# Will this change to a Trainium2 kernel pass its check?

The kernel runs 3 model parts in a row (loftr, citri, dsdec) on the 8 cores of one Trainium2 chip. It is written with Tile and Bass and kept as a source tree under src/, which a build step joins into one file. The check builds it, runs it in the instruction-level simulator with the race detector on, and compares the outputs with a reference. The source before the change passes.

## The change

~~~diff
--- a/src/citri/conv.py
+++ b/src/citri/conv.py
@@ -21,7 +21,7 @@
         at += m
     ready = (((k.pool, n.pool + 2),), ((k.pool, n.pool + 3), (k.dve, n.dve + 1)))
     return n._replace(dve=n.dve + 1, pool=n.pool + 5), ready
-def run(k, n, ready, half):
+def run(k, n, ready):
     nc, a = k.nc, k.a
     for s, b in enumerate(ORDER):
         for sem, value in ready[s // 4] if s % 4 == 0 else ():
@@ -31,8 +31,6 @@
         if s in (2, 5, 7):
             ins.then_inc(k.pe, 1)
             n = n._replace(pe=n.pe + 1)
-        if s == 4:
-            n = half(n)
     return n
 def parts(a, i):
     out, at, m = [], 0, (3, 3, 2)[i]
--- a/src/citri/gate.py
+++ b/src/citri/gate.py
@@ -26,7 +26,7 @@
     return n._replace(pe=n.pe + 1)
 def gather(k):
     exchange.broadcast(k.tc, (k.a.e2r[:], k.a.e2s[:], exchange.GATHER))
-def excite(k, n):
+def excite(k, n, more):
     nc, a = k.nc, k.a
     nc.vector.tensor_reduce(a.sq[:, 0:1], a.e2r[:, :, SQ], AX.X, OP.add).then_inc(k.dve, 1)
     nc.scalar.wait_ge(k.dve, n.dve + 1)
@@ -35,19 +35,20 @@
     for h in range(2):
         out = a.x3f[:].rearrange("p b (q h c) -> p h b q c", q=4, h=2)[:, h]
         nc.vector.tensor_tensor(out, parts[:, h, 0], parts[:, 1 - h, 1], OP.add).then_inc(k.dve, 1)
+    n, act = more(n._replace(act=n.act + 1, dve=n.dve + 3)), n.act + 1
     stream.wait(nc.tensor, k, WEX)
-    nc.tensor.wait_ge(k.act, n.act + 1)
+    nc.tensor.wait_ge(k.act, act)
     for o in range(8):
         ins = nc.tensor.matmul(a.f32(4)[:, o:o + 1], a.wex[:, o * 128:o * 128 + 128], a.sqb[:], start=True, stop=True)
     ins.then_inc(k.pe, 1)
     nc.vector.wait_ge(k.pe, n.pe + 1)
     nc.vector.tensor_tensor(a.gl[:, 1, :], a.f32(4)[:, 0:8], a.vc2[:, VEC["b_ex"]:VEC["b_ex"] + 8], OP.add).then_inc(k.dve, 1)
-    nc.scalar.wait_ge(k.dve, n.dve + 4)
+    nc.scalar.wait_ge(k.dve, n.dve + 1)
     nc.scalar.activation(out=a.gl[:, 1, :], in_=a.gl[:, 1, :], func=AF.Tanh, scale=0.5).then_inc(k.act, 1)
     nc.scalar.preload_act_table_set("natural_log_exp_and_others")
-    nc.vector.wait_ge(k.act, n.act + 2)
+    nc.vector.wait_ge(k.act, n.act + 1)
     nc.vector.scalar_tensor_tensor(a.gl[:, 2, :], a.gl[:, 1, :], 1.0, a.gl[:, 0, :], OP.add, OP.mult).then_inc(k.dve, 1)
-    return n._replace(pe=n.pe + 1, act=n.act + 2, dve=n.dve + 5)
+    return n._replace(pe=n.pe + 1, act=n.act + 1, dve=n.dve + 2)
 def forward(k, n):
     nc, a = k.nc, k.a
     x = a.e2r[:, :, X].rearrange("p r (b c) -> p b r c", b=4)
--- a/src/citri/norm.py
+++ b/src/citri/norm.py
@@ -1,26 +1,27 @@
 from src.citri import conv
 from src.citri.config import ORDER, VEC
 from src.common import consts, norms
-def run(k, n, pe, wait, filled, more):
+def run(k, n, pe, fill):
     nc, a = k.nc, k.a
     for i, (engine, copy, sem) in enumerate(((nc.scalar, nc.scalar.copy, k.act), (nc.vector, nc.vector.tensor_copy, k.dve), (nc.scalar, nc.scalar.copy, k.act))):
         engine.wait_ge(k.pe, pe - 2 + i)
         for src, b, c, m in conv.parts(a, i):
             copy(a.ub[:, b, c], src).then_inc(sem, 1)
-    n = n._replace(act=n.act + 4, dve=n.dve + 2)
-    consts.warm(k, 2, 8)
-    nc.tensor.wait_ge(k.act, n.act)
-    nc.tensor.wait_ge(k.dve, n.dve)
+    n = u = n._replace(act=n.act + 4, dve=n.dve + 2)
+    n = fill(0, n)
+    nc.tensor.wait_ge(k.act, u.act)
+    nc.tensor.wait_ge(k.dve, u.dve)
     n = norms.mean(k, n, a.ones10[:], 2, 128, [a.ub[:, b, :] for b in range(8)], a.mu2[:])
-    n = wait(n)
-    consts.warm(k, 6, 6)
+    n = fill(1, n)
     spans = (slice(0, 3), slice(3, 6), slice(6, 8))
     n = norms.center(k, n, [(src, a.c2[:, b, c], a.mu2[:, c], m) for i in range(3) for src, b, c, m in conv.parts(a, i)],
                      [(a.c2[:, s, :], a.c2q[:, s, :], 2 * i + 2) for i, s in enumerate(spans)])
-    n = filled(n)
-    n = norms.deviation(k, n, a.ones10[:], 3, 128, [(a.c2q[:, b, :], n.act - 2 + b // 3) for b in range(8)], a.eps[:, 1:2], a.rs3[:])
-    n = more(n)
-    return norms.scale(k, n, a.c2, a.rs3[:], a.h3, 128, a.vc2, [VEC["g_a"] + b for b in ORDER])
+    squares = n.act
+    n = fill(2, n)
+    n = norms.deviation(k, n, a.ones10[:], 3, 128, [(a.c2q[:, b, :], squares - 2 + b // 3) for b in range(8)], a.eps[:, 1:2], a.rs3[:])
+    act = n.act
+    n = fill(3, n)
+    return norms.scale(k, n, act, a.c2, a.rs3[:], a.h3, 128, a.vc2, [VEC["g_a"] + b for b in ORDER])
 def bias(k, n):
     k.nc.vector.wait_ge(k.act, n.act)
     bias = k.a.vc2[:, VEC["b_a"]:VEC["b_a"] + 8].rearrange("p (h q) -> p q h", h=2)
--- a/src/citri/plan.py
+++ b/src/citri/plan.py
@@ -1,8 +1,8 @@
 WUP, WDOWN, WSQ, WEX = 5, 7, 8, 16
 DENSE = (
-    "ones10 vc2 diag wup wdown wsq vr3 vc3 csb cs turn ub mu2 c2 c2q rs3 gb2 hid2 pat qs qpad whose "
+    "ones10 vc2 diag wup wdown wsq vr3 vc3 csb cs turn ub mu2 c2 c2q rs3 pat qs qpad whose "
 )
 PAIR = (
-    "ident brow pat y0o gb2 h3p hid2 vc2 wup wdown wsq ysb psend wgate wuk wukT lat3 lat4 rot wkv wex "
+    "brow pat y0o gb2 h3 h3p hid2 vc2 wup wdown wsq ysb psend wgate latT2 lat3 lat4 rot wkv wex "
 )
 
--- a/src/common/norms.py
+++ b/src/common/norms.py
@@ -25,9 +25,9 @@
     nc.scalar.wait_ge(k.act, n.act + 1)
     nc.scalar.activation(out=rstd, in_=rstd, func=AF.Exp, scale=-0.5).then_inc(k.act, 1)
     return n._replace(pe=n.pe + 1, act=n.act + 2)
-def scale(k, n, c, rstd, out, width, vectors, gains):
+def scale(k, n, act, c, rstd, out, width, vectors, gains):
     nc = k.nc
-    nc.vector.wait_ge(k.act, n.act)
+    nc.vector.wait_ge(k.act, act)
     for b, g in enumerate(gains):
         nc.vector.scalar_tensor_tensor(out[:, b, 0:width], c[:, b, :], vectors[:, g:g + 1], rstd, OP.mult, OP.mult).then_inc(k.dve, 1)
     return n._replace(dve=n.dve + len(gains))
--- a/src/dsdec/cache.py
+++ b/src/dsdec/cache.py
@@ -1,13 +1,14 @@
 from src.common import stream
 from src.dsdec.plan import LAT, ROT, WUK
 from src.common import transposes
-def keys(k, n, bank):
-    nc, a = k.nc, k.a
-    stream.wait(nc.tensor, k, WUK)
-    transposes.turn(k, bank, ((a.wuk[:, c, h, :], h * 512 + c * 128) for h in range(2) for c in range(4))).then_inc(k.pe, 1)
-    nc.vector.wait_ge(k.pe, n.pe + 1)
-    nc.vector.tensor_copy(a.wukT[:].rearrange("p h c -> p (h c)"), a.bf(bank)).then_inc(k.dve, 1)
-    return n._replace(pe=n.pe + 1, dve=n.dve + 1)
+def turn_keys(k, n, bank):
+    stream.wait(k.nc.tensor, k, WUK)
+    transposes.turn(k, bank, ((k.a.wuk[:, c, h, :], h * 512 + c * 128) for h in range(2) for c in range(4))).then_inc(k.pe, 1)
+    return n._replace(pe=n.pe + 1)
+def copy_keys(k, n, bank, pe):
+    k.nc.vector.wait_ge(k.pe, pe)
+    k.nc.vector.tensor_copy(k.a.wukT[:].rearrange("p h c -> p (h c)"), k.a.bf(bank)).then_inc(k.dve, 1)
+    return n._replace(dve=n.dve + 1)
 def turned(k, n, first, banks):
     for i, (*pair, act, dve) in enumerate(banks):
         for h in range(2):
--- a/src/dsdec/plan.py
+++ b/src/dsdec/plan.py
@@ -1,6 +1,6 @@
 LAT, WUK, WQ, ROT, WUV, WO, WGATE, WUP, WDOWN = (4, 10, 11, 13, 14, 17), 9, 12, 15, 18, 22, 23, 24, 25
 GATE = (
-    "ident ones5 eps e2r sq sqb vc2 gl wex x3f x3 x3q xg vc3 r3 r3c ones10 wq3 wkv qn qr turn wukT rot rotT lat3 lat4 lat5 latT3 latT4 latT5 wuv0 wuv1 wuv2 wdown hid2 precv yT y0o y1T "
+    "ident ones5 eps e2r sq sqb vc2 gl wex wuk x3f x3 x3q xg vc3 r3 r3c ones10 wq3 wkv qn qr turn wukT rot rotT lat3 lat4 lat5 latT3 latT4 latT5 wuv0 wuv1 wuv2 wdown hid2 precv yT y0o y1T "
 )
 ATTEND = (
     "ones5 ident eps qall qpad kvall latn lsq newg lrs vc3 krt turn latT0 latT1 latT2 latT3 latT4 latT5 rotT newT P smx sown snew dg PT whose pn PTn lat0 lat1 lat2 lat3 lat4 lat5 ctxT wuv0 wuv1 wuv2 "
--- a/src/loftr/mlp.py
+++ b/src/loftr/mlp.py
@@ -21,7 +21,7 @@
     n = filled(n)
     n = norms.deviation(k, n, a.ones5[:], 0, NP, [(a.c1q[:, b, :], n.act - 1 + b // 2) for b in range(4)], a.eps[:, 0:1], a.rs2[:])
     consts.warm(k, 1, 16)
-    return norms.scale(k, n, a.c1, a.rs2[:], a.h2, NP, a.vc1, [VEC["g_m"] + b for b in range(4)])
+    return norms.scale(k, n, n.act, a.c1, a.rs2[:], a.h2, NP, a.vc1, [VEC["g_m"] + b for b in range(4)])
 def bias(k, n):
     k.nc.vector.wait_ge(k.act, n.act)
     k.nc.vector.tensor_copy(k.a.h2[:, :, NP:NP + 1], k.a.vc1[:, VEC["b_m"]:VEC["b_m"] + 4].unsqueeze(2)).then_inc(k.dve, 1)
--- a/src/loftr/out.py
+++ b/src/loftr/out.py
@@ -1,17 +1,19 @@
 from src.citri.config import OWN_IN
 from src.common import transposes
 C = (150, 32)
-PIECES = ((OWN_IN[0], 3, 0, 0), (C, 4, 0, 0), (OWN_IN[1], 4, 512, 32))
+PIECES = ((OWN_IN[0], 4, 0, 0), (C, 5, 0, 0), (OWN_IN[1], 5, 512, 32))
 def turn(k, n):
-    for (first, m), bank, at, _ in PIECES:
+    for i, ((first, m), bank, at, _) in enumerate(PIECES):
         ins = transposes.turn(k, bank, ((k.a.y0c[:, b, first:first + m], at + b * 128) for b in range(4)))
-    ins.then_inc(k.pe, 1)
-    return n._replace(pe=n.pe + 1)
-def copy(k, n, pe, mark):
-    k.nc.vector.wait_ge(k.pe, pe)
-    for i, ((_, m), bank, at, row) in enumerate(PIECES):
-        k.nc.vector.tensor_copy(k.a.y0r[row:row + m, min(i, 1), :], k.a.bf(bank)[:m, at:at + 512]).then_inc(mark, 1)
-    return n
+        if i != 1:
+            ins.then_inc(k.pe, 1)
+    return n._replace(pe=n.pe + 2)
+def copy(k, n, pe, pieces):
+    for i in pieces:
+        (_, m), bank, at, row = PIECES[i]
+        k.nc.scalar.wait_ge(k.pe, pe - 1 + min(i, 1))
+        k.nc.scalar.copy(k.a.y0r[row:row + m, min(i, 1), :], k.a.bf(bank)[:m, at:at + 512]).then_inc(k.act, 1)
+    return n._replace(act=n.act + len(pieces))
 def stored(k, every, out):
     own = [(out[first:first + n, :], k.a.y0r[row:row + n, t, :]) for first, n, row, t in ((96, 116, 0, 0), (0, 12, 32, 1), (1024, 32, 0, 1))]
     return own + [(out[first:last, :], every[first:last, :]) for first, last in ((212, 1024), (12, 96), (1056, 1280))]
--- a/src/loftr/plan.py
+++ b/src/loftr/plan.py
@@ -4,6 +4,6 @@
     "csb "
 )
 DENSE = (
-    "ident e0 eps edge lat0 lat1 lat2 latT0 latT1 latT2 wuk wq3 sall sn sd qT neg mixT x brow wo x1b ones5 mu1 c1 c1q rs2 h2 gb1 vc1 wmup hid1 wmdown y0c y0o "
+    "ident e0 eps edge lat0 lat1 lat2 latT0 latT1 wuk wq3 sall sn sd qT neg mixT x brow wo x1b ones5 mu1 c1 c1q rs2 h2 gb1 vc1 wmup hid1 wmdown y0c y0o "
 )
 
--- a/src/schedule.py
+++ b/src/schedule.py
@@ -43,7 +43,7 @@
     return wait, lambda n: cache.copied(k, n, b, (bank,), before[0], alone=True)
 def second(k, n):
     a = k.a
-    with section(k, "dense", "01234567", plan1.DENSE + plan2.DENSE, ("h3", 1, "h3"), ("y0r", 3, "y0r")):
+    with section(k, "dense", "01234567", plan1.DENSE + plan2.DENSE, ("h3", 1, "h3"), ("y0r", 1, "y0r")):
         stream.behind(k, 1)
         n = vectors.columns(k, n)
         n = mlp.bias(k, n)
@@ -63,30 +63,41 @@
         stream.run(k, plan3.WUK, [load3.keys(k), *(load3.cache(k, b) for b in range(1, 3)), load3.queries(k)])
         down.bias(k)
         n, ready = conv.edges(k, n)
-        n = conv.run(k, n, ready, lambda n: out.copy(k, out.turn(k, n), n.pe + 1, k.mark.y0r))
+        n = conv.run(k, n, ready)
         c = n.pe
         n = vectors.blank(k, n)
-        pe, banks = [], ((6, 7, 0, 0),)
-        def more(n):
+        pe, one, two = [], ((4, 6, n.act + 5, 0),), []
+        def fill(i, n):
             pe.append(n.pe)
-            return cache.turned(k, n, 2, banks)
-        n = norm2.run(k, n, c, *between(k, 1, (4, 5, 0, 0)), more)
+            if i == 0:
+                return out.copy(k, out.turn(k, n), n.pe + 2, (0,))
+            if i == 1:
+                return cache.turned(k, n, 1, one)
+            if i == 2:
+                n = cache.copied(k, n, 1, one, pe[1], alone=True)
+                two.append((7, 4, 0, n.dve))
+                return n
+            k.nc.scalar.preload_act_table_set("gelu_apprx_tanh_and_others")
+            return out.copy(k, cache.turned(k, n, 2, two), pe[0] + 2, (1, 2))
+        n = norm2.run(k, n, c, fill)
         k.nc.vector.wait_ge(k.dve, n.dve)
         k.nc.vector.nop().then_inc(k.mark.h3, 1)
-        n, d = cache.copied(k, n, 2, banks, pe[0]), n.dve
-        n = u = up.run(k, n, True, d)
+        k.nc.scalar.wait_ge(k.act, n.act)
+        k.nc.scalar.nop().then_inc(k.mark.y0r, 1)
         close(k, n, "dense")
     k.tc.no_sync_barrier()
-    return n, [u.act - 3 + b for b in range(4)]
-def half(k, n, free):
-    with section(k, "pair", "0123", plan2.PAIR, ("gate", 3, "e2s", "45")):
+    return n, pe[3], two
+def half(k, n, pe, two):
+    with section(k, "pair", "01237", plan2.PAIR, ("gate", 3, "e2s", "45")):
         n = vectors.pad(k, n, k.a.wgate)
-        n = cache.keys(k, n, 4)
+        dve = n.dve
+        n = cache.copied(k, n, 2, two, pe)
+        n = up.run(k, n, True, dve)
         before = n.act
         stream.behind(k, 2)
         stream.run(k, plan3.LAT[3], [load3.cache(k, 3), load3.cache(k, 4), load3.rotary(k), load2.excite(k)])
         load3.latent(k)
-        n = up.run(k, n, False, free=free, between=down.rows(k, n, before))
+        n = up.run(k, n, False, free=[before - 3 + b for b in range(4)], between=down.rows(k, n, before))
         n = n._replace(pe=n.pe + 1)
         n = gate.sums(k, n, k.mark.gate)
         m, act = n, n.act
@@ -101,11 +112,12 @@
         stream.behind(k, 3)
         stream.run(k, plan3.LAT[5], load3.third(k))
         n = down.own(k, n, range(5))
-        n = gate.excite(k, n)
+        t = cache.turn_keys(k, n, 5)
+        n = gate.excite(k, t, lambda n: cache.copy_keys(k, n, 5, t.pe))
         n = w = down.own(k, n, range(5, 8))
         spots = ((2, 3, 0, 0),)
         n = cache.turned(k, n, 3, spots)
-        consts.warm(k, 5, 6)
+        consts.warm(k, 0, 6)
         n = gate.forward(k, n)
         n = f = query3.norm(k, n)
         n = c = cache.copied(k, n, 3, spots, w.pe, alone=True)
@@ -161,10 +173,10 @@
     n = first(k)
     state.gather(k)
     stream.release(k)
-    n, free = second(k, n)
+    n, *two = second(k, n)
     pair.norm(k)
     stream.release(k)
-    n = half(k, n, free)
+    n = half(k, n, *two)
     gate.gather(k)
     stream.release(k)
     pair.parts(k, n, lambda arm: rows.arm_sends(k, arm, out.places(k, k.y0), k.far.y0, k.sent.y0), k.y0[:, :], a.y0r[:])
~~~

## Review

The diff moves the copies of latent block 2 and the own up pass from the section dense to pair of src/schedule.py, moves the y0r copies within dense, and changes banks, tiles and marks. This read of the file around those hunks asks in which order the calls of second and half stand, which banks each names, and what follows the excite call with its bank 5 and the warm call on bank 0.

~~~text
$ cat -n src/schedule.py | sed -n '30,109p'
30	        n = query.project(k, n)
31	        n = load2.taps(k, n)
32	        n = load2.columns(k, n)
33	        n = load.columns(k, n)
34	        n = consts.means(k, n)
35	        n = state.blank(k, n)
36	        close(k, n, "state")
37	    return n
38	def between(k, b, bank):
39	    before = []
40	    def wait(n):
41	        before.append(n.pe)
42	        return cache.turned(k, n, b, (bank,))
43	    return wait, lambda n: cache.copied(k, n, b, (bank,), before[0], alone=True)
44	def second(k, n):
45	    a = k.a
46	    with section(k, "dense", "01234567", plan1.DENSE + plan2.DENSE, ("h3", 1, "h3"), ("y0r", 3, "y0r")):
47	        stream.behind(k, 1)
48	        n = vectors.columns(k, n)
49	        n = mlp.bias(k, n)
50	        n = norm2.bias(k, n)
51	        n = conv.diagonals(k, n, range(8))
52	        n = down.begin(k, n)
53	        stream.run(k, plan1.WMUP, [*load.weights(k, "w_mup", "w_mdown"), load3.cache(k, 0)])
54	        consts.warm(k, 5, 30)
55	        n = state.total(k, n)
56	        n = query.mix(k, n)
57	        n = o = oproj.run(k, n)
58	        n = mlp.norm(k, n, *between(k, 0, (3, 4, 0, 0)))
59	        n = mlp.up(k, n)
60	        n = vectors.turn(k, n)
61	        n = mlp.down(k, n)
62	        stream.run(k, plan2.WUP, load2.second(k, o.pe))
63	        stream.run(k, plan3.WUK, [load3.keys(k), *(load3.cache(k, b) for b in range(1, 3)), load3.queries(k)])
64	        down.bias(k)
65	        n, ready = conv.edges(k, n)
66	        n = conv.run(k, n, ready, lambda n: out.copy(k, out.turn(k, n), n.pe + 1, k.mark.y0r))
67	        c = n.pe
68	        n = vectors.blank(k, n)
69	        pe, banks = [], ((6, 7, 0, 0),)
70	        def more(n):
71	            pe.append(n.pe)
72	            return cache.turned(k, n, 2, banks)
73	        n = norm2.run(k, n, c, *between(k, 1, (4, 5, 0, 0)), more)
74	        k.nc.vector.wait_ge(k.dve, n.dve)
75	        k.nc.vector.nop().then_inc(k.mark.h3, 1)
76	        n, d = cache.copied(k, n, 2, banks, pe[0]), n.dve
77	        n = u = up.run(k, n, True, d)
78	        close(k, n, "dense")
79	    k.tc.no_sync_barrier()
80	    return n, [u.act - 3 + b for b in range(4)]
81	def half(k, n, free):
82	    with section(k, "pair", "0123", plan2.PAIR, ("gate", 3, "e2s", "45")):
83	        n = vectors.pad(k, n, k.a.wgate)
84	        n = cache.keys(k, n, 4)
85	        before = n.act
86	        stream.behind(k, 2)
87	        stream.run(k, plan3.LAT[3], [load3.cache(k, 3), load3.cache(k, 4), load3.rotary(k), load2.excite(k)])
88	        load3.latent(k)
89	        n = up.run(k, n, False, free=free, between=down.rows(k, n, before))
90	        n = n._replace(pe=n.pe + 1)
91	        n = gate.sums(k, n, k.mark.gate)
92	        m, act = n, n.act
93	        n = down.partial(k, n, range(1), act)
94	        n = gate.squeeze(k, n, k.mark.gate)
95	        n = down.partial(k, n, range(1, 8), act)
96	        close(k, n, "pair")
97	    return n
98	def third(k, n):
99	    a = k.a
100	    with section(k, "gate", "01234567", plan3.GATE, ("kvs", 1, "kvs"), ("qs", 2, "qs"), ("y1r", 1, "y1r")):
101	        stream.behind(k, 3)
102	        stream.run(k, plan3.LAT[5], load3.third(k))
103	        n = down.own(k, n, range(5))
104	        n = gate.excite(k, n)
105	        n = w = down.own(k, n, range(5, 8))
106	        spots = ((2, 3, 0, 0),)
107	        n = cache.turned(k, n, 3, spots)
108	        consts.warm(k, 5, 6)
109	        n = gate.forward(k, n)
~~~

Lines 44 to 109 showed the order: in the old text the copies of block 2 and up.run with True ran in dense, keys on bank 4 in pair, and warm on bank 5 after down.own. They did not show what the bank string and the marks do. This search for section, close, f32, bf and mark asks where the section and the banks are defined.

~~~text
$ grep -rnE 'def (section|close|f32|bf|warm|behind|wait|turn|turned|copied|mean|center|deviation|partial|own|rows|run|partial|sums|squeeze|pad|blank|edges|release|no_sync)\(|k\.mark\b|mark=|psum' src
src/citri/down.py:16:def rows(k, n, act):
src/citri/down.py:37:def partial(k, n, blocks, act):
src/citri/down.py:48:def own(k, n, blocks):
src/citri/norm.py:4:def run(k, n, pe, wait, filled, more):
src/citri/gate.py:8:def sums(k, n, mark):
src/citri/gate.py:18:def squeeze(k, n, mark):
src/citri/conv.py:11:def edges(k, n):
src/citri/conv.py:24:def run(k, n, ready, half):
src/citri/up.py:7:def run(k, n, own, dve=0, free=(), between=None):
src/citri/out.py:1:def turn(k, n, dve, mark):
src/citri/pair.py:6:        exchange.to_partner(k, ((k.mark.h3, 1),), k.a.h3p[:], k.a.h3[:], k.pair.h3, k.pair.credit)
src/citri/pair.py:7:        k.nc.gpsimd.nop().then_inc(k.mark.pair, 1)
src/citri/pair.py:12:        k.nc.gpsimd.nop().then_inc(k.mark.parts, 1)
src/schedule.py:29:        n = kv.state(k, n, k.mark.state)
src/schedule.py:40:    def wait(n):
src/schedule.py:66:        n = conv.run(k, n, ready, lambda n: out.copy(k, out.turn(k, n), n.pe + 1, k.mark.y0r))
src/schedule.py:75:        k.nc.vector.nop().then_inc(k.mark.h3, 1)
src/schedule.py:91:        n = gate.sums(k, n, k.mark.gate)
src/schedule.py:94:        n = gate.squeeze(k, n, k.mark.gate)
src/schedule.py:113:        n = query3.project(k, n, f, (k.dve, c.dve), k.mark.kvs)
src/schedule.py:114:        n = query3.absorb(k, n, k.mark.qs)
src/schedule.py:115:        k.nc.tensor.wait_ge(k.mark.qs, 2)
src/schedule.py:120:        n = out2.turn(k, n, g.dve, k.mark.y1r)
src/schedule.py:155:        n = context.mix(k, n, k.mark.mixs)
src/schedule.py:159:def run(k):
src/schedule.py:176:        k.nc.gpsimd.nop().then_inc(k.mark.rows1, 1)
src/schedule.py:181:        n = oproj3.oproj(k, n, k.mark.os)
src/schedule.py:185:        rows.landed(k, k.y0, k.far.y0, 3, k.mark.y0)
src/schedule.py:193:        n = mlp3.gate(k, n, k.mark.hid3)
src/schedule.py:197:        rows.landed(k, k.y1, k.far.y1, 2, k.mark.y1)
src/common/arena.py:98:        self.bank = [nc.alloc_psum_tensor(f"bank{i}", [128, 512], F32) for i in range(BANKS)]
src/common/arena.py:101:    def f32(self, i):
src/common/arena.py:103:    def bf(self, i):
src/common/sections.py:2:def section(k, name, banks, names, *ready):
src/common/sections.py:3:    done = {(getattr(k.fin, name), CLOSERS): k.a.pick(names, banks)} | {(getattr(k.mark, m), value): k.a.pick(*what) for m, value, *what in ready}
src/common/sections.py:6:    return k.tc.tile_critical(name=mark, done={(getattr(k.mark, mark), 1): list(tensors)})
src/common/sections.py:7:def close(k, n, name):
src/common/stream.py:2:def run(k, first, loads):
src/common/stream.py:12:def wait(engine, k, i):
src/common/stream.py:14:def release(k):
(64 lines in all)
~~~

The search pointed to src/citri/down.py, lines 16, 37 and 48, for rows, partial and own. The section machinery is in src/common/sections.py and the PSUM banks start at src/common/arena.py line 98. Around the moved keys turn on bank 5 and the moved warm on bank 0 stands down.own: which banks does it write, who reads them, and with which waits?

~~~text
$ cat -n src/citri/down.py | sed -n '1,75p'
1	from src.citri.config import NEXT, SUM, VEC
2	from src.citri.pair import HALF
3	from src.citri.plan import WDOWN
4	from src.common import stream
5	from src.common.gemm import block, product
6	from src.common.ops import AF, OP
7	W, BANK = 14, 5
8	def begin(k, n):
9	    a = k.a
10	    k.nc.gpsimd.memset(a.pat[:, 0:6], 1.0).then_inc(k.pool, 1)
11	    k.nc.gpsimd.memset(a.pat[:, 6:7], 128.0).then_inc(k.pool, 1)
12	    k.nc.gpsimd.memset(a.pat[:, 7:14], 0.0).then_inc(k.pool, 1)
13	    return n._replace(pool=n.pool + 3)
14	def bias(k):
15	    k.nc.sync.dma_start(out=k.a.brow[0:1, 0:2, :].rearrange("o i c -> o (i c)"), in_=k.ins["citri_b_down0"].rearrange("(o c) -> o c", o=1)).then_inc(k.small.bdown, 16)
16	def rows(k, n, act):
17	    nc, a = k.nc, k.a
18	    out = [a.f32(BANK)[:, o * W:o * W + W] for o in range(8)]
19	    def piece(i):
20	        nc.tensor.wait_ge(k.act, act + i + 1)
21	        for o in range(8):
22	            ins = nc.tensor.matmul(out[o], block(a.wdown, i, o), a.hid2[:, i, :, NEXT.start:SUM + 1:2], start=False, stop=i == 7, skip_group_check=True)
23	        return ins
24	    def between(o):
25	        if o == 0:
26	            stream.wait(nc.tensor, k, WDOWN)
27	            nc.tensor.wait_ge(k.small.bdown, 16)
28	            nc.tensor.wait_ge(k.act, act)
29	            for i in range(8):
30	                nc.tensor.matmul(out[i], a.brow[:, i // 4, i % 4 * 128:i % 4 * 128 + 128], a.pat[:], start=i == 0, stop=False, skip_group_check=True)
31	        elif o > 1:
32	            piece(o - 2)
33	        if o == 7:
34	            piece(6)
35	            piece(7).then_inc(k.pe, 1)
36	    return between
37	def partial(k, n, blocks, act):
38	    nc, a = k.nc, k.a
39	    for i, o in enumerate(blocks):
40	        out = a.f32(o % 4)[:, 0:128]
41	        if o >= 4:
42	            nc.tensor.wait_ge(k.act, act + o - 3)
43	        product(k, out, ((block(a.wdown, i, o), a.hid2[:, i, 1, 0:128]) for i in range(8))).then_inc(k.pe, 1)
44	        at = VEC["b_down"] + o
45	        nc.scalar.wait_ge(k.pe, n.pe + i + 1)
46	        nc.scalar.activation(out=a.psend[:, o, :], in_=out, func=AF.Identity, bias=a.vc2[:, at:at + 1]).then_inc(k.act, 1)
47	    return n._replace(pe=n.pe + len(blocks), act=n.act + len(blocks))
48	def own(k, n, blocks):
49	    for o in blocks:
50	        ins = product(k, k.a.f32(6 + o // 4)[:, o % 4 * 128:o % 4 * 128 + 128], ((block(k.a.wdown, i, o), k.a.hid2[:, i, 0, 0:128]) for i in range(8)))
51	        if o % 4 == 3:
52	            ins.then_inc(k.pe, 1)
53	            n = n._replace(pe=n.pe + 1)
54	    return n
55	def scaled(k, n, pe):
56	    for o in range(8):
57	        k.nc.scalar.wait_ge(k.pe, pe - 1 + o // 4)
58	        k.nc.scalar.mul(k.a.yT[:, o, :], k.a.f32(6 + o // 4)[:, o % 4 * 128:o % 4 * 128 + 128], k.a.gl[:, 2, o:o + 1]).then_inc(k.act, 1)
59	    return n._replace(act=n.act + 8)
60	def gated(k, n, act):
61	    nc, a = k.nc, k.a
62	    nc.vector.wait_ge(k.pair.parts, HALF)
63	    for o in range(8):
64	        nc.vector.scalar_tensor_tensor(a.y1T[:, o, :], a.precv[:, o, :], a.gl[:, 2, o:o + 1], a.y0o[:, o % 4, :], OP.mult, OP.add).then_inc(k.dve, 1)
65	    nc.vector.wait_ge(k.act, act)
66	    for h in range(2):
67	        s = slice(4 * h, 4 * h + 4)
68	        nc.vector.wait_ge(k.dve, n.dve + 4 * h + 4)
69	        nc.vector.tensor_tensor(a.y1T[:, s, :], a.y1T[:, s, :], a.yT[:, s, :], OP.add).then_inc(k.dve, 1)
70	    return n._replace(dve=n.dve + 10)
~~~

Lines 48 to 58 of src/citri/down.py showed own on bank 6 for blocks 0 to 3 and bank 7 for blocks 4 to 7, and lines 7 and 18 showed rows on bank 5; so neither bank 5 nor bank 0 belongs to own. The diff feeds new tuples such as (4, 6, n.act + 5, 0) to cache.turned. What do turned and copied wait for, on which engines, and what do their fields mean?

~~~text
$ cat -n src/dsdec/cache.py | sed -n '1,60p'
1	from src.common import stream
2	from src.dsdec.plan import LAT, ROT, WUK
3	from src.common import transposes
4	def keys(k, n, bank):
5	    nc, a = k.nc, k.a
6	    stream.wait(nc.tensor, k, WUK)
7	    transposes.turn(k, bank, ((a.wuk[:, c, h, :], h * 512 + c * 128) for h in range(2) for c in range(4))).then_inc(k.pe, 1)
8	    nc.vector.wait_ge(k.pe, n.pe + 1)
9	    nc.vector.tensor_copy(a.wukT[:].rearrange("p h c -> p (h c)"), a.bf(bank)).then_inc(k.dve, 1)
10	    return n._replace(pe=n.pe + 1, dve=n.dve + 1)
11	def turned(k, n, first, banks):
12	    for i, (*pair, act, dve) in enumerate(banks):
13	        for h in range(2):
14	            k.nc.tensor.wait_ge(*((k.dve, dve) if h else (k.act, act)))
15	            if h == 0:
16	                stream.wait(k.nc.tensor, k, LAT[first + i])
17	            cols = [slice(128 * (2 * h + c), 128 * (2 * h + c) + 128) for c in range(2)]
18	            transposes.turn(k, pair[h], ((k.a.lat[first + i][:, j, cols[c]], c * 512 + j * 128) for c in range(2) for j in range(4))).then_inc(k.pe, 1)
19	    return n._replace(pe=n.pe + 2 * len(banks))
20	def copied(k, n, first, banks, pe, alone=False):
21	    nc = k.nc
22	    act, dve = (nc.scalar, nc.scalar.copy, k.act), (nc.vector, nc.vector.tensor_copy, k.dve)
23	    for i, (*pair, _, _) in enumerate(banks):
24	        for h, (engine, copy, sem) in enumerate((dve if alone else act, dve)):
25	            engine.wait_ge(k.pe, pe + 2 * i + h + 1)
26	            copy(k.a.latT[first + i][:, 2 * h:2 * h + 2, :].rearrange("p c s -> p (c s)"), k.a.bf(pair[h])).then_inc(sem, 1)
27	    m = len(banks)
28	    return n._replace(act=n.act + (0 if alone else m), dve=n.dve + (2 * m if alone else m))
29	def latents(k, n, first, banks):
30	    banks = [(x, y, n.act + left, n.dve + left) for x, y, left in banks]
31	    return copied(k, turned(k, n, first, banks), first, banks, n.pe)
32	def rotary(k, n, banks):
33	    nc, a = k.nc, k.a
34	    stream.wait(nc.tensor, k, ROT)
35	    for i in range(3):
36	        bank = a.bf(banks[i])
37	        transposes.turn(k, banks[i], ((a.rot[:, 2 * i + b, j, :], b * 512 + j * 128) for b in range(2) for j in range(4))).then_inc(k.pe, 1)
38	        engine, copy, sem = ((nc.scalar, nc.scalar.copy, k.act) if i == 1 else (nc.vector, nc.vector.tensor_copy, k.dve))
39	        engine.wait_ge(k.pe, n.pe + i + 1)
40	        copy(a.rotT[:, 2 * i:2 * i + 2, :].rearrange("p b s -> p (b s)"), bank[0:64, :]).then_inc(sem, 1)
41	    return n._replace(pe=n.pe + 3, act=n.act + 1, dve=n.dve + 2)
~~~

Lines 11 to 28 of src/dsdec/cache.py showed that turned waits on act for its first bank and on dve for its second, and that copied with alone uses the vector engine and counts dve twice; the pe bases pe[1] and pe[3] fit. Open: sharing of banks across the early-ended dense section. How do section and close in src/common/sections.py take tiles and release them?

~~~text
$ grep -rnE . src/common/sections.py
1:CLOSERS = 4
2:def section(k, name, banks, names, *ready):
3:    done = {(getattr(k.fin, name), CLOSERS): k.a.pick(names, banks)} | {(getattr(k.mark, m), value): k.a.pick(*what) for m, value, *what in ready}
4:    return k.tc.tile_critical(name=name, done=done)
5:def solo(k, mark, *tensors):
6:    return k.tc.tile_critical(name=mark, done={(getattr(k.mark, mark), 1): list(tensors)})
7:def close(k, n, name):
8:    for engine, sem, count in ((k.nc.tensor, k.pe, n.pe), (k.nc.scalar, k.act, n.act), (k.nc.vector, k.dve, n.dve), (k.nc.gpsimd, k.pool, n.pool)):
9:        engine.wait_ge(sem, count)
10:        engine.nop().then_inc(getattr(k.fin, name), 1)
~~~

The diff lengthens the life of wuk to the section gate and of h3 to pair, so memory sharing is open as a hazard: where does src/common/arena.py place wuk?

~~~text
$ cat -n src/common/arena.py | sed -n '1,80p'
1	from src.common.ops import BF, F32
2	BASE, END = 16640, 229344
3	BANKS = 8
4	def lay(base, *items):
5	    out = {}
6	    for name, shape, dtype in items:
7	        size = 4 if dtype == F32 else 2
8	        for n in shape[1:]:
9	            size *= n
10	        out[name] = (base, shape, dtype)
11	        base += -(-size // 32) * 32
12	    return out, base
13	CONST = [
14	    ("ident", [128, 128], BF), ("ones5", [128, 128], BF), ("ones10", [128, 128], BF), ("ones11", [128, 128], BF),
15	    ("e0", [128, 182], BF), ("edge", [128, 4], F32), ("eps", [128, 4], F32), ("brow", [128, 4, 512], BF),
16	    ("vr1", [8, 128], BF), ("vr1b", [20, 128], BF), ("vc1", [128, 28], F32), ("vr2", [88, 128], BF), ("vr2b", [57, 128], BF), ("vc2", [128, 145], F32),
17	    ("vr3", [36, 128], BF), ("vc3", [128, 36], F32), ("turn", [64, 64], BF),
18	    ("whose", [96, 2, 6], BF), ("cs", [64, 2], F32), ("csb", [64, 2], BF),
19	]
20	ACT1 = [
21	    ("x", [128, 2, 512], BF), ("xh", [128, 2, 512], BF), ("st1", [128, 2, 6], F32), ("mv1", [128, 2, 2], F32), ("rs1", [128, 2], F32),
22	    ("hT", [128, 4, 182], BF), ("neg", [128, 2, 512], F32), ("ek", [128, 2, 512], BF), ("kk", [128, 2, 512], BF), ("vv", [128, 2, 4, 129], BF),
23	    ("ssend", [128, 4, 65], BF), ("sall", [128, 8, 260], BF), ("sn", [128, 4, 128], BF), ("sd", [128, 4, 128], BF),
24	    ("qT", [128, 4, 182], BF), ("mixT", [128, 4, 182], BF), ("x1b", [128, 4, 182], BF), ("c1", [128, 4, 182], BF), ("c1q", [128, 4, 182], BF),
25	    ("mu1", [128, 182], F32), ("rs2", [128, 182], F32), ("h2", [128, 4, 183], BF), ("gb1", [128, 8], F32), ("hid1", [128, 8, 182], BF),
26	]
27	KEEP = [("y0c", [128, 4, 182], BF), ("y0o", [128, 4, 128], BF), ("y0r", [128, 2, 512], BF)]
28	ACT2 = [
29	    ("ub", [128, 8, 128], BF), ("c2", [128, 8, 128], BF), ("c2q", [128, 8, 128], BF), ("mu2", [128, 128], F32), ("rs3", [128, 128], F32),
30	    ("h3", [128, 8, 129], BF), ("gb2", [128, 8], F32), ("h3p", [128, 8, 129], BF),
31	    ("hid2", [128, 8, 2, 132], BF), ("pat", [128, 14], BF), ("precv", [128, 8, 128], BF), ("yT", [128, 8, 128], BF), ("ysb", [128, 8], BF),
32	    ("e2s", [128, 121], BF), ("e2r", [128, 8, 121], BF), ("sq", [128, 4], F32), ("sqb", [128, 1], BF), ("gl", [128, 3, 8], F32),
33	    ("y1T", [128, 8, 128], BF), ("y1r", [128, 1024], BF),
34	]
35	ACT3 = [
36	    ("x3f", [128, 8, 48], F32), ("x3", [128, 8, 48], BF), ("x3q", [128, 8, 48], BF), ("xg", [128, 16, 48], BF), ("r3", [128, 48], F32), ("r3c", [48, 1], F32),
37	    ("qn", [128, 2, 48], BF), ("qr", [64, 2, 48], BF), ("qs", [128, 8, 10, 6], BF), ("qall", [128, 8, 10, 6], BF), ("qpad", [128, 5, 6, 32], BF),
38	    ("kvs", [48, 72], BF), ("kvall", [6, 8, 72], BF), ("latn", [6, 512], BF), ("lsq", [128, 24], BF), ("newg", [128, 4, 6], F32), ("lrs", [128, 6], F32), ("krt", [64, 6], BF),
39	    ("newT", [128, 5, 6], BF), ("P", [96, 2, 512], BF), ("smx", [96, 2, 6], F32), ("sown", [96, 2, 3], F32), ("snew", [96, 2], F32), ("dg", [96, 2, 96], BF), ("PT", [128, 2, 4, 96], BF), ("pn", [96, 2, 6], BF), ("PTn", [6, 2, 96], BF), ("ctxT", [128, 4, 96], BF),
40	    ("y2T", [128, 16, 48], BF), *((f"y2r{q}", [48, 512], BF) for q in range(4)), ("rotT", [64, 6, 512], BF),
41	]
42	PSEND = [("psend", [128, 8, 128], BF)]
43	ACT3B = [
44	    ("mixs", [128, 16, 6], BF), ("mixall", [128, 8, 96], BF), ("os", [128, 2, 48], BF), ("oall", [128, 8, 96], BF),
45	    ("xn", [128, 16, 48], F32), ("xnq", [128, 16, 48], BF), ("xg2", [128, 16, 48], BF), ("r4", [128, 48], F32),
46	    ("gt", [128, 3, 48], F32), ("tt", [128, 3, 48], F32), ("ut", [128, 3, 48], F32), ("hid3", [128, 3, 48], BF), ("fs", [128, 96], BF),
47	]
48	W1 = [("wk", [128, 4, 512], BF), ("wv", [128, 4, 512], BF), ("wq", [128, 4, 512], BF), ("wo", [128, 4, 512], BF)]
49	W1B = [("wdown", [128, 8, 1024], BF)]
50	W1C = [("wupg", [128, 16, 384], BF)]
51	W2 = [("wmup", [128, 4, 1024], BF), ("wmdown", [128, 8, 512], BF)]
52	W2B = [("wgate", [128, 16, 384], BF), ("hidall", [128, 8, 144], BF), ("fall", [128, 8, 96], BF)]
53	W3 = [("wup", [128, 8, 1024], BF)]
54	W3B = [(f"wuv{b}", [128, 2048], BF) for b in range(4)]
55	W4 = [(f"latT{b}", [128, 4, 512], BF) for b in range(3)]
56	DIAG = [("diag", [128, 8, 11, 128], BF)]
57	DIAGB = [*((f"latT{b}", [128, 4, 512], BF) for b in range(3, 6)), ("wo3", [128, 16, 256], BF)]
58	LATE = [("wdown3", [128, 24, 256], BF)]
59	OWN = [("wq3", [128, 16, 384], BF), ("wsq", [128, 8, 128], BF), ("wex", [128, 1024], BF), *((f"lat{b}", [128, 4, 512], BF) for b in range(6)),
60	       ("rot", [128, 6, 4, 64], BF),
61	       ("wkv", [128, 16, 72], BF), ("wuk", [128, 4, 2, 128], BF), ("wukT", [128, 2, 512], BF)]
62	def plan():
63	    spots, marks = {}, {}
64	    def put(mark, base, items, room=None):
65	        got, end = lay(base, *items)
66	        assert room is None or end <= base + room, (mark, end - base, room)
67	        spots.update(got)
68	        marks[mark] = end
69	        return end
70	    a = put("const", BASE, CONST)
71	    b = max(put("act1", a, ACT1), put("act3", a, ACT3))
72	    c = put("keep", b, KEEP)
73	    d = put("act2", c, ACT2)
74	    put("psend", spots["c2"][0], PSEND, 2048)
75	    put("act3b", c, ACT3B, 12832)
76	    e = put("w1", d, W1)
77	    put("w1b", d, W1B, e - d)
78	    put("w1c", d, W1C, e - d)
79	    f = put("w2", e, W2)
80	    put("w2b", e, W2B, f - e)
~~~

Lines 1 to 10 of src/common/sections.py showed that a section lists tiles and banks under closers of four engines, plus marks. Lines 59 to 61 of src/common/arena.py put wuk and wukT in the group OWN. The diff drops ident from PAIR, hid2 and gb2 from DENSE: who touches ident, hid2, gb2 and h3 in the moved code?

~~~text
$ grep -rnE 'a\.(hid2|gb2|ident|h3|y0r|wuk)\b|def (blank|pad|warm|turn|behind|pick|wait|release|columns|mean|center|deviation)\(' src
src/citri/down.py:22:            ins = nc.tensor.matmul(out[o], block(a.wdown, i, o), a.hid2[:, i, :, NEXT.start:SUM + 1:2], start=False, stop=i == 7, skip_group_check=True)
src/citri/down.py:43:        product(k, out, ((block(a.wdown, i, o), a.hid2[:, i, 1, 0:128]) for i in range(8))).then_inc(k.pe, 1)
src/citri/down.py:50:        ins = product(k, k.a.f32(6 + o // 4)[:, o % 4 * 128:o % 4 * 128 + 128], ((block(k.a.wdown, i, o), k.a.hid2[:, i, 0, 0:128]) for i in range(8)))
src/citri/norm.py:23:    return norms.scale(k, n, a.c2, a.rs3[:], a.h3, 128, a.vc2, [VEC["g_a"] + b for b in ORDER])
src/citri/norm.py:27:    k.nc.vector.tensor_copy(k.a.h3[:, :, 128].rearrange("p (q h) -> p q h", h=2), bias).then_inc(k.dve, 1)
src/citri/up.py:9:    x, j, width = (a.h3, 0, 129) if own else (a.h3p, 1, 128)
src/citri/up.py:21:            nc.vector.tensor_tensor(a.gb2[:, o:o + 1], out[:, 128:129], a.vc2[:, at:at + 1], OP.add).then_inc(k.dve, 1)
src/citri/up.py:25:            nc.scalar.activation(out=a.hid2[:, o, j, 0:128], in_=out[:, 0:128], func=AF.Gelu_apprx_tanh, bias=a.gb2[:, o:o + 1],
src/citri/up.py:26:                                 accum_out=a.hid2[:, o, j, SUM:SUM + 1]).then_inc(k.act, 1)
src/citri/load.py:17:def columns(k, n):
src/citri/out.py:1:def turn(k, n, dve, mark):
src/citri/out.py:5:        ins = nc.tensor.transpose(a.bf(6)[:, b * 128:b * 128 + 128], a.y1T[:, b, :], a.ident[:])
src/citri/pair.py:5:    with solo(k, "pair", k.a.h3[:], k.a.h3p[:]):
src/citri/pair.py:6:        exchange.to_partner(k, ((k.mark.h3, 1),), k.a.h3p[:], k.a.h3[:], k.pair.h3, k.pair.credit)
src/schedule.py:40:    def wait(n):
src/schedule.py:170:    pair.parts(k, n, lambda arm: rows.arm_sends(k, arm, out.places(k, k.y0), k.far.y0, k.sent.y0), k.y0[:, :], a.y0r[:])
src/common/arena.py:99:    def pick(self, names, banks=""):
src/common/stream.py:12:def wait(engine, k, i):
src/common/stream.py:14:def release(k):
src/common/stream.py:18:def behind(k, i):
src/common/consts.py:14:    nc.gpsimd.memset(a.ident[:], 0.0).then_inc(k.pool, 1)
src/common/consts.py:16:    nc.gpsimd.affine_select(out=a.ident[:], in_=a.ident[:], compare_op=OP.not_equal, fill=1.0, base=0, pattern=[[-1, 128]], channel_multiplier=1).then_inc(k.pool, 1)
src/common/consts.py:22:def warm(k, bank, count):
src/common/consts.py:41:def turn(k, n, rows, count, bank, out):
src/common/transposes.py:1:def turn(k, bank, pieces):
src/common/transposes.py:4:        ins = k.nc.tensor.transpose(k.a.bf(bank)[0:m, at:at + n], src, k.a.ident[0:n, 0:n])
src/common/norms.py:3:def mean(k, n, ones, bank, width, rounded, mu):
src/common/norms.py:10:def center(k, n, parts, squares):
src/common/norms.py:19:def deviation(k, n, ones, bank, width, squares, eps, rstd):
src/loftr/state.py:4:def blank(k, n):
src/loftr/state.py:13:    product(k, out, ((a.ident[:], a.sall[:, r, :]) for r in range(8))).then_inc(k.pe, 1)
src/loftr/load.py:34:def columns(k, n):
src/loftr/out.py:5:def turn(k, n):
src/loftr/out.py:13:        k.nc.vector.tensor_copy(k.a.y0r[row:row + m, min(i, 1), :], k.a.bf(bank)[:m, at:at + 512]).then_inc(mark, 1)
src/loftr/out.py:16:    own = [(out[first:first + n, :], k.a.y0r[row:row + n, t, :]) for first, n, row, t in ((96, 116, 0, 0), (0, 12, 32, 1), (1024, 32, 0, 1))]
src/loftr/out.py:19:    return [[(every[96 + 116 * r:212 + 116 * r, :], k.a.y0r[0:116, 0, :]), (every[12 * r:12 * r + 12, :], k.a.y0r[32:44, 1, :]),
src/loftr/out.py:20:               (every[1024 + 32 * r:1056 + 32 * r, :], k.a.y0r[0:32, 1, :])] for r in range(8)]
src/loftr/oproj.py:12:            add(b, a.x[:m, t, c], a.ident[:m, :m], start=b % 2 == 0 and t == 0, cols=slice(first, first + m))
src/dsdec/latent.py:5:def turn(k, n):
src/dsdec/final.py:4:def blank(k, n):
(50 lines in all)
~~~

The search showed ident used in src/common/transposes.py line 4 and, among the citri files it listed, in src/citri/out.py line 5, hid2 and gb2 written at lines 21 to 26 of src/citri/up.py, h3 read at its line 9. The listing stopped at 40 of 50, so pad stayed open. Now up.run enters pair with banks 7 and 4 still read by copied: which banks, waits and engines does it use?

~~~text
$ grep -rnE . src/citri/up.py
1:from src.citri.config import ORDER, SUM, VEC
2:from src.citri.pair import HALF
3:from src.citri.plan import WUP
4:from src.common import stream
5:from src.common.gemm import block, product
6:from src.common.ops import AF, OP
7:def run(k, n, own, dve=0, free=(), between=None):
8:    nc, a = k.nc, k.a
9:    x, j, width = (a.h3, 0, 129) if own else (a.h3p, 1, 128)
10:    if not own:
11:        nc.tensor.wait_ge(k.pair.h3, HALF)
12:    for o in range(8):
13:        out = a.f32(o % 4)
14:        if o >= 4 or not own:
15:            nc.tensor.wait_ge(k.act, n.act + o - 3 if o >= 4 else free[o])
16:        ready = [[(k.dve, dve - 7 + i), stream.landed(k, WUP + b // 4)] if own and o == 0 else [] for i, b in enumerate(ORDER)]
17:        product(k, out[:, 0:width], ((block(a.wup, b, o), x[:, i, 0:width], *ready[i]) for i, b in enumerate(ORDER))).then_inc(k.pe, 1)
18:        if own:
19:            at = VEC["b_up"] + o
20:            nc.vector.wait_ge(k.pe, n.pe + o + 1)
21:            nc.vector.tensor_tensor(a.gb2[:, o:o + 1], out[:, 128:129], a.vc2[:, at:at + 1], OP.add).then_inc(k.dve, 1)
22:            nc.scalar.wait_ge(k.dve, n.dve + o + 1)
23:        nc.scalar.wait_ge(k.pe, n.pe + o + 1)
24:        with nc.allow_low_precision(reason="sums of 128 positions as operands of PE"):
25:            nc.scalar.activation(out=a.hid2[:, o, j, 0:128], in_=out[:, 0:128], func=AF.Gelu_apprx_tanh, bias=a.gb2[:, o:o + 1],
26:                                 accum_out=a.hid2[:, o, j, SUM:SUM + 1]).then_inc(k.act, 1)
27:        if between:
28:            between(o)
29:    return n._replace(pe=n.pe + 8, act=n.act + 8, dve=n.dve + (8 if own else 0))
~~~

Line 16 of src/citri/up.py counts backwards from dve per block of h3, so a dve taken after pad does not make the wait earlier. Line 15 skips bank waits for the own pass, outputs 0 to 3. The diff puts out.turn on banks 4 and 5 before the mean and block 1 on banks 4 and 6 between the mean and center: which banks do conv, sums and squeeze in src/citri write, and after which waits?

~~~text
$ grep -rnE 'f32\(|bf\(|preload|BANK|transposes|k\.(act|dve|pe), |vectors|a\.ident|ready = |\(0, |def (pad|blank|turn)' src/citri
src/citri/down.py:7:W, BANK = 14, 5
src/citri/down.py:18:    out = [a.f32(BANK)[:, o * W:o * W + W] for o in range(8)]
src/citri/down.py:20:        nc.tensor.wait_ge(k.act, act + i + 1)
src/citri/down.py:28:            nc.tensor.wait_ge(k.act, act)
src/citri/down.py:35:            piece(7).then_inc(k.pe, 1)
src/citri/down.py:40:        out = a.f32(o % 4)[:, 0:128]
src/citri/down.py:42:            nc.tensor.wait_ge(k.act, act + o - 3)
src/citri/down.py:43:        product(k, out, ((block(a.wdown, i, o), a.hid2[:, i, 1, 0:128]) for i in range(8))).then_inc(k.pe, 1)
src/citri/down.py:45:        nc.scalar.wait_ge(k.pe, n.pe + i + 1)
src/citri/down.py:46:        nc.scalar.activation(out=a.psend[:, o, :], in_=out, func=AF.Identity, bias=a.vc2[:, at:at + 1]).then_inc(k.act, 1)
src/citri/down.py:50:        ins = product(k, k.a.f32(6 + o // 4)[:, o % 4 * 128:o % 4 * 128 + 128], ((block(k.a.wdown, i, o), k.a.hid2[:, i, 0, 0:128]) for i in range(8)))
src/citri/down.py:52:            ins.then_inc(k.pe, 1)
src/citri/down.py:57:        k.nc.scalar.wait_ge(k.pe, pe - 1 + o // 4)
src/citri/down.py:58:        k.nc.scalar.mul(k.a.yT[:, o, :], k.a.f32(6 + o // 4)[:, o % 4 * 128:o % 4 * 128 + 128], k.a.gl[:, 2, o:o + 1]).then_inc(k.act, 1)
src/citri/down.py:64:        nc.vector.scalar_tensor_tensor(a.y1T[:, o, :], a.precv[:, o, :], a.gl[:, 2, o:o + 1], a.y0o[:, o % 4, :], OP.mult, OP.add).then_inc(k.dve, 1)
src/citri/down.py:65:    nc.vector.wait_ge(k.act, act)
src/citri/down.py:68:        nc.vector.wait_ge(k.dve, n.dve + 4 * h + 4)
src/citri/down.py:69:        nc.vector.tensor_tensor(a.y1T[:, s, :], a.y1T[:, s, :], a.yT[:, s, :], OP.add).then_inc(k.dve, 1)
src/citri/norm.py:7:        engine.wait_ge(k.pe, pe - 2 + i)
src/citri/norm.py:12:    nc.tensor.wait_ge(k.act, n.act)
src/citri/norm.py:13:    nc.tensor.wait_ge(k.dve, n.dve)
src/citri/norm.py:17:    spans = (slice(0, 3), slice(3, 6), slice(6, 8))
src/citri/norm.py:25:    k.nc.vector.wait_ge(k.act, n.act)
src/citri/norm.py:27:    k.nc.vector.tensor_copy(k.a.h3[:, :, 128].rearrange("p (q h) -> p q h", h=2), bias).then_inc(k.dve, 1)
src/citri/config.py:2:OWN_IN, OWN_OUT = ((6, 116), (133, 12)), ((0, 116), (127, 12))
src/citri/config.py:8:ORDER = (0, 4, 1, 5, 2, 6, 3, 7)
src/citri/gate.py:2:from src.citri.down import BANK, W
src/citri/gate.py:7:ROWS, X, SQ = slice(0, 96), slice(96, 120), 120
src/citri/gate.py:10:    y = a.f32(BANK)[:, 0:8 * W].rearrange("p (b j c) -> p b j c", b=8, j=2)
src/citri/gate.py:13:    nc.vector.wait_ge(k.pe, n.pe)
src/citri/gate.py:15:        nc.vector.tensor_reduce(a.ysb[:], y[:, :, :, 6], AX.X, OP.add).then_inc(k.dve, 1)
src/citri/gate.py:21:    nc.tensor.wait_ge(k.dve, n.dve)
src/citri/gate.py:22:    out = a.f32(4)[:, 0:1]
src/citri/gate.py:23:    product(k, out, ((a.wsq[:, i, :], a.ysb[:, i:i + 1]) for i in range(8))).then_inc(k.pe, 1)
src/citri/gate.py:24:    nc.vector.wait_ge(k.pe, n.pe + 1)
src/citri/gate.py:31:    nc.vector.tensor_reduce(a.sq[:, 0:1], a.e2r[:, :, SQ], AX.X, OP.add).then_inc(k.dve, 1)
src/citri/gate.py:32:    nc.scalar.wait_ge(k.dve, n.dve + 1)
src/citri/gate.py:33:    nc.scalar.activation(out=a.sqb[:], in_=a.sq[:, 0:1], func=AF.Relu, scale=1 / 1024, bias=a.vc2[:, VEC["b_sq"]:VEC["b_sq"] + 1]).then_inc(k.act, 1)
src/citri/gate.py:37:        nc.vector.tensor_tensor(out, parts[:, h, 0], parts[:, 1 - h, 1], OP.add).then_inc(k.dve, 1)
src/citri/gate.py:39:    nc.tensor.wait_ge(k.act, n.act + 1)
(82 lines in all)
~~~

Line 21 of src/citri/gate.py makes bank 4 of squeeze wait on dve, so it follows the copy of latT2; src/citri/down.py line 28 makes bank 5 wait on act. The listing showed no bank of conv. In the diff bank 6 is now filled before center reads conv.parts: which banks hold the convolution, and what do edges, ready and run order before out.turn?

~~~text
$ cat -n src/citri/conv.py | sed -n '1,50p'
1	from src.citri.config import CONV_N, FIRST, ORDER, OWN_IN, OWN_OUT, TAPS
2	from src.common.ops import OP, spread
3	from src.common.gemm import product
4	BANKS = (0, 1, 7)
5	def diagonals(k, n, blocks):
6	    for b in blocks:
7	        taps = k.a.vc2[:, 0:88].rearrange("p (j b) -> p j b", b=8)[:, :, b]
8	        k.nc.gpsimd.affine_select(out=k.a.diag[:, b], in_=spread(taps, 2, 128), compare_op=OP.is_equal, fill=0.0, base=0,
9	                                  pattern=[[0, TAPS], [-1, 128]], channel_multiplier=1).then_inc(k.pool, 1)
10	    return n._replace(pool=n.pool + len(blocks))
11	def edges(k, n):
12	    nc, a = k.nc, k.a
13	    early, late = (128, 5, 2), (122, 6, 3)
14	    for engine, sem, h, (first, m, e) in ((nc.gpsimd, k.pool, 0, early), (nc.gpsimd, k.pool, 0, late), (nc.vector, k.dve, 1, early), (nc.gpsimd, k.pool, 1, late)):
15	        cols = a.y0c[:, 2 * h:2 * h + 2, first:first + m]
16	        engine.wait_ge(*((k.act, n.act) if h else (k.dve, n.dve)))
17	        engine.tensor_scalar(cols, cols, a.edge[:, e:e + 1], None, OP.mult).then_inc(sem, 1)
18	    at = 0
19	    for first, m in OWN_IN:
20	        nc.gpsimd.tensor_copy(a.y0o[:, :, at:at + m], a.y0c[:, :, first:first + m]).then_inc(k.pool, 1)
21	        at += m
22	    ready = (((k.pool, n.pool + 2),), ((k.pool, n.pool + 3), (k.dve, n.dve + 1)))
23	    return n._replace(dve=n.dve + 1, pool=n.pool + 5), ready
24	def run(k, n, ready, half):
25	    nc, a = k.nc, k.a
26	    for s, b in enumerate(ORDER):
27	        for sem, value in ready[s // 4] if s % 4 == 0 else ():
28	            nc.tensor.wait_ge(sem, value)
29	        out = a.f32(BANKS[s // 3])[:, (s % 3) * CONV_N:(s % 3 + 1) * CONV_N]
30	        ins = product(k, out, ((a.diag[:, b, j, :], a.y0c[:, b % 4, FIRST + j:FIRST + j + CONV_N]) for j in range(TAPS)))
31	        if s in (2, 5, 7):
32	            ins.then_inc(k.pe, 1)
33	            n = n._replace(pe=n.pe + 1)
34	        if s == 4:
35	            n = half(n)
36	    return n
37	def parts(a, i):
38	    out, at, m = [], 0, (3, 3, 2)[i]
39	    bank = a.f32(BANKS[i])[:, 0:m * CONV_N].rearrange("p (b c) -> p b c", b=m)
40	    for first, n in OWN_OUT:
41	        out.append((bank[:, :, first:first + n], slice(3 * i, 3 * i + m), slice(at, at + n), m))
42	        at += n
43	    return out
~~~

Line 4 of src/citri/conv.py puts the convolution in banks 0, 1 and 7, so banks 4, 5 and 6 are not its own, and bank 7 is refilled only after deviation. Lines 16, 22 and 28 order earlier dve work before conv and earlier act work before its second half. The wait for WUK now stands in gate, behind the later loads: how do wait, run, landed and behind in src/common/stream.py count?

~~~text
$ grep -rnE . src/common/stream.py
1:from src.common.kernel import RING
2:def run(k, first, loads):
3:    sp = k.nc.sync
4:    for i, (out, src, credits) in enumerate(loads, first):
5:        if i >= RING:
6:            sp.wait_ge(k.ring[i % RING], 16 * (i // RING))
7:        for sem, value in credits:
8:            sp.wait_ge(sem, value)
9:        sp.dma_start(out=out, in_=src).then_inc(k.ring[i % RING], 16)
10:def landed(k, i):
11:    return k.ring[i % RING], 16 * (i // RING + 1)
12:def wait(engine, k, i):
13:    engine.wait_ge(*landed(k, i))
14:def release(k):
15:    k.tc.no_sync_barrier()
16:    k.nc.gpsimd.nop().then_inc(k.go, 1)
17:    k.tc.no_sync_barrier()
18:def behind(k, i):
19:    k.nc.sync.wait_ge(k.go, i)
~~~

Lines 5 to 11 of src/common/stream.py showed that a load i waits for 16 times the whole part of i over RING before reusing its ring entry, so the late wait for WUK is met by its own round. Open are the readers of wukT, the later users of bank 5, and the table set name gelu_apprx_tanh_and_others: where does the source name these?

~~~text
$ grep -rnE 'preload_act_table_set|wukT|(f32|bf)\(5\)|k, n, f, \(k\.dve|def (project|absorb)\(|gelu_apprx|cache\.keys|mark\.y0r|mark\.qs|a\.latT|\(5, |, 5\)|wait_ge\(\*' src
src/citri/gate.py:47:    nc.scalar.preload_act_table_set("natural_log_exp_and_others")
src/citri/plan.py:6:    "ident brow pat y0o gb2 h3p hid2 vc2 wup wdown wsq ysb psend wgate wuk wukT lat3 lat4 rot wkv wex "
src/citri/conv.py:16:        engine.wait_ge(*((k.act, n.act) if h else (k.dve, n.dve)))
src/schedule.py:66:        n = conv.run(k, n, ready, lambda n: out.copy(k, out.turn(k, n), n.pe + 1, k.mark.y0r))
src/schedule.py:84:        n = cache.keys(k, n, 4)
src/schedule.py:105:        n = w = down.own(k, n, range(5, 8))
src/schedule.py:113:        n = query3.project(k, n, f, (k.dve, c.dve), k.mark.kvs)
src/schedule.py:114:        n = query3.absorb(k, n, k.mark.qs)
src/schedule.py:115:        k.nc.tensor.wait_ge(k.mark.qs, 2)
src/schedule.py:119:        n = cache.latents(k, n, 4, ((4, 0, 0), (5, 7, 0)))
src/schedule.py:136:        n = u = scores.past(k, n, 0, range(2, 5))
src/schedule.py:190:        stream.behind(k, 5)
src/common/arena.py:61:       ("wkv", [128, 16, 72], BF), ("wuk", [128, 4, 2, 128], BF), ("wukT", [128, 2, 512], BF)]
src/common/stream.py:13:    engine.wait_ge(*landed(k, i))
src/loftr/query.py:6:def project(k, n):
src/loftr/config.py:2:ROWS = ((0, 128, 6, 6), (128, 22, 5, 5), (150, 32, 0, 0))
src/loftr/kv.py:5:def project(k, n, ready):
src/loftr/mlp.py:46:    nc.scalar.preload_act_table_set("natural_log_exp_and_others")
src/loftr/load.py:14:    for at, tile, first, n in ((pid * 116 + 90, 0, 0, 128), ((pid * 12 + 91) % 96, 1, 0, 5), (pid * 12, 1, 5, 17), (pid * 32 + 1024, 1, 22, 32)):
src/loftr/load.py:25:    act.preload_act_table_set("natural_log_exp_and_others")
src/dsdec/query.py:15:    product(k, a.f32(5)[:, 0:48], ((a.ones10[:], a.x3q[:, b, :]) for b in range(8))).then_inc(k.pe, 1)
src/dsdec/query.py:17:    for i, (out, src, m) in enumerate(((a.r3[:], a.f32(5)[:, 0:48], 128), (a.r3c[:], a.f32(0)[0:48, 0:1], 48))):
src/dsdec/query.py:23:def project(k, n, factor, left, mark):
src/dsdec/query.py:29:            nc.tensor.wait_ge(*left)
src/dsdec/query.py:45:def absorb(k, n, mark):
src/dsdec/query.py:52:            ins = nc.tensor.matmul(a.f32(5)[:, at:at + 48], a.wukT[:, h, c * 128:c * 128 + 128], a.qn[:, h, :], start=True, stop=True)
src/dsdec/query.py:58:    nc.scalar.copy(qs[:, 0:8], a.f32(5)[:, 0:384].rearrange("p (i s b) -> p i s b", i=8, s=8)).then_inc(mark, 1)
src/dsdec/mlp.py:18:    product(k, a.f32(5)[:, 0:48], ((a.ones11[:], a.xnq[:, b, :], *[(k.act, n.act + b // 8 + 1)] * (b % 8 == 0)) for b in range(16))).then_inc(k.pe, 1)
src/dsdec/mlp.py:20:    nc.scalar.activation(out=a.r4[:], in_=a.f32(5)[:, 0:48], func=AF.Ln, bias=a.eps[:, 1:2]).then_inc(k.act, 1)
src/dsdec/mlp.py:23:    nc.scalar.preload_act_table_set("exp_and_others")
src/dsdec/plan.py:3:    "ident ones5 eps e2r sq sqb vc2 gl wex x3f x3 x3q xg vc3 r3 r3c ones10 wq3 wkv qn qr turn wukT rot rotT lat3 lat4 lat5 latT3 latT4 latT5 wuv0 wuv1 wuv2 wdown hid2 precv yT y0o y1T "
src/dsdec/cache.py:9:    nc.vector.tensor_copy(a.wukT[:].rearrange("p h c -> p (h c)"), a.bf(bank)).then_inc(k.dve, 1)
src/dsdec/cache.py:14:            k.nc.tensor.wait_ge(*((k.dve, dve) if h else (k.act, act)))
src/dsdec/cache.py:26:            copy(k.a.latT[first + i][:, 2 * h:2 * h + 2, :].rearrange("p c s -> p (c s)"), k.a.bf(pair[h])).then_inc(sem, 1)
src/dsdec/scores.py:18:            keys = a.latT[b][:, c, :] if c < 4 else a.rotT[:, b, :]
src/dsdec/load.py:16:    return [cache(k, 5), *(values(k, b) for b in range(3))]
~~~

The last search showed wukT read at line 52 of src/dsdec/query.py, line 29 of that file waiting on the passed dve, and bank 5 next used at line 15. It showed no earlier use of the gelu table name, so that name stays open. The hazards of banks, counts and ring are weighed below. Does the changed kernel pass the check?

## Verdict

1. The change moves the own up pass and the copies of latent block 2 into pair, the keys turn into gate, and the y0r copies to the scalar engine inside norm.
2. Banks in dense: conv.py line 4 gives 0, 1, 7. Lines 16, 22 and 28 order earlier dve work before conv and earlier act work before its second half, hence both before out.turn on banks 4 and 5. Block 1 waits for n.act + 5: four ub copies plus one y0r copy. Bank 7 is refilled after deviation, whose squares come from center; bank 4 waits for the dve of its copies.
3. Banks in pair: cache.py lines 25 and 26 read 7 and 4; gate.py line 21 waits on dve before bank 4, and down.py line 28 on act before bank 5.
4. Counts: up.py line 16 counts back from dve; pad does not make it earlier. The free list keeps its formula, the last four act counts of the own up pass; its values are three higher, since the y0r copies now count on act. In excite, dve grows by 3 + 1 + 2, the 1 for the keys copy, against 5 before.
5. Keys: stream.py lines 5 to 11 make the late WUK wait safe. The old warm on bank 5 would have hit the copy; the lines read show no reader of bank 0 in gate between the keys turn and warm; query.py line 17 reads it later. The gl operations follow the copy on vector; query.py line 29 precedes absorb.
6. Open: the gelu table name, the bodies of norms.py and gate.forward, and the order before query.py line 15. The main risk, bank 5 reuse, likely holds.

Forecast: passes.

## The check

~~~text
tile_stack_loftr_citri_dsdec.py: 49 modules, 1671 lines
Relative error of output 0 in the simulator: 2.717e-03
Relative error of output 1 in the simulator: 4.004e-03
Relative error of output 2 in the simulator: 4.576e-03
1 passed
~~~

## What the pass rests on

The run printed 1 passed, with relative errors 2.717e-03, 4.004e-03 and 4.576e-03, so the open points did no harm. In gate, warm is called after excite, which issues the vector copy of the keys from bank 5. What does warm in src/common/consts.py, lines 22 to 24, write to its bank, and does it wait for anything?

~~~text
$ cat -n src/common/consts.py | sed -n '18,44p'
18	def means(k, n):
19	    for t, v in ((k.a.ones10[:], 1 / 1024), (k.a.ones11[:], 1 / 2048)):
20	        k.nc.vector.memset(t, v).then_inc(k.dve, 1)
21	    return n._replace(dve=n.dve + 2)
22	def warm(k, bank, count):
23	    for i in range(count):
24	        k.nc.tensor.matmul(k.a.f32(bank)[:, 0:128], k.a.ones5[:], k.a.ones5[:], start=True, stop=True)
25	def edges(k, engine, pid):
26	    table = np.ones((8, 128, 4), np.float32)
27	    own = np.zeros(256, np.float32)
28	    for first, count, before, after in ROWS:
29	        own[first + before:first + count - after] = 1
30	    table[:, :, 0], table[:, :, 1] = own[:128], own[128:]
31	    table[0, :, 2] = 0
32	    table[7, :, 3] = 0
33	    masks = k.nc.inline_tensor(table, name="masks")
34	    engine.dma_start(out=k.a.edge[:], in_=masks[bass.ds(pid, 1), :, :].rearrange("o p f -> (o p) f")).then_inc(k.small.edge, 16)
35	def rows(engine, sem, tile, vectors):
36	    at = 0
37	    for v in vectors:
38	        flat = v.rearrange("(r c) -> r c", c=128) if len(v.shape) == 1 else v.rearrange("j (b c) -> (j b) c", c=128)
39	        engine.dma_start(out=tile[at:at + flat.shape[0], :], in_=flat).then_inc(sem, 16)
40	        at += flat.shape[0]
41	def turn(k, n, rows, count, bank, out):
42	    nc, a = k.nc, k.a
43	    transposes.turn(k, bank, ((rows[0:count, :], 0),)).then_inc(k.pe, 1)
44	    nc.scalar.wait_ge(k.pe, n.pe + 1)
~~~

Lines 22 to 24 of src/common/consts.py showed that warm writes columns 0 to 127 of its bank by matmul and contains no wait. In the changed gate section the bank number alone keeps it off the keys. Does putting bank 5 back make the race detector object to the write against the vector copy into wukT?

The bank choice of consts.warm in third guards the turned keys. turn_keys leaves them in bank 5, and the vector engine copies that bank to wukT inside excite. After that the tensor engine waits for the load of wex and for sqb on act, and in turned for a load with act and dve at 0; the lines read show no wait of the tensor engine, between the turn and warm, on a dve count that includes the copy. With warm on bank 5 its matmuls overwrite columns 0 to 127 without an order against that copy, so the race detector should report the write and the read, even if the copy ends first in simulated time.

~~~diff
--- a/src/schedule.py
+++ b/src/schedule.py
@@ -117,7 +117,7 @@
         n = w = down.own(k, n, range(5, 8))
         spots = ((2, 3, 0, 0),)
         n = cache.turned(k, n, 3, spots)
-        consts.warm(k, 0, 6)
+        consts.warm(k, 5, 6)
         n = gate.forward(k, n)
         n = f = query3.norm(k, n)
         n = c = cache.copied(k, n, 3, spots, w.pe, alone=True)
~~~

The build should succeed and the simulator should stop with a RaceCondition on bank5 in PSUM, between a matmul of warm at src/common/consts.py line 24 and the vector tensor_copy of copy_keys in src/dsdec/cache.py.

~~~text
tile_stack_loftr_citri_dsdec.py: 49 modules, 1671 lines
E   concourse.bass_interp.WorkerRaceCondition: Worker process crashed during simulation: 4 (exit code 1)
E   Worker 4 raised bass_rust.PsumBankConflict: PSUM bank conflict (core 3): PE WRITE(bank5) and the earlier DVE READ(bank5) both use PSUM bank 5, partitions 0-31, and nothing orders them: the earlier instruction is DVE instruction #102 and engine PE is only synchronized with DVE instructions through #99. Two engines may not access one 2048-byte PSUM bank within the same 32-partition quadrant at the same time, reads included and whether or not their bytes overlap (here partitions 0-127 on DVE and 0-127 on PE): the bank is one single-ported RAM per partition and the hardware does not arbitrate. On trn2 the NEFF runs to completion and NRT reports TRAINIUM_NC_ERROR_TYPE_PSUM_COLLISION (NRT_EXEC_COMPLETED_WITH_ERR, code 1004), a colliding read can return corrupted data and a colliding Activation or DVE write is mostly dropped; measured for every pairing of a PE write, an Activation read or write and a DVE read or write in one block, clean across quadrants and across banks. Order the two with a semaphore wait, or put them on different banks. (neuron-cc's scheduler fences such pairs, in a 
E   Prior Instruction I-3201 : DVE TensorCopy wait:S[mark_gate]>=3 out=[dt.bfloat16@timed_kernel/wukT_245_set:[[1024, 128], [1, 1024]]] in=[dt.bfloat16@bank5_set:[[1024, 128], [1, 1024]]]  update:S[at_dve]++1 layer=timed_kernel
E   Current Instruction I-3262 :  PE Matmult out=[dt.float32@bank5_set:[[512, 128], [1, 128]]] in=[dt.bfloat16@timed_kernel/ones5_95_set:[[128, 128], [1, 128]], dt.bfloat16@timed_kernel/ones5_95_set:[[128, 128], [1, 128]]] start_tensor_calc=True stop_tensor_calc=True tile_size=(128, 128) tile_position=(0, 0)  layer=timed_kernel
E   Prior READ AP: PhysicalAccessPattern(ap=[[1024, 128], [1, 1024]], offset=0, dtype=dt.bfloat16, dynamic_ap_info=None, memref='bank5', memsetref='bank5_set', shape_register=None, bass_ap=None)
E   Current WRITE AP: PhysicalAccessPattern(ap=[[512, 128], [1, 128]], offset=0, dtype=dt.float32, dynamic_ap_info=None, memref='bank5', memsetref='bank5_set', shape_register=None, bass_ap=None)
E   Prior Instruction Traceback:
E     File "test_sim_stack_loftr_citri_dsdec.py", line 1161, in test_tile_stack_loftr_citri_dsdec
E       _rtest()
E     File "test_sim_stack_loftr_citri_dsdec.py", line 867, in test_tile_stack_loftr_citri_dsdec
E       _ret = tile_stack_loftr_citri_dsdec_kernel(tc, ins, outs)
E     File "src/main.py:9, in tile_stack_loftr_citri_dsdec_kernel
E       schedule__run(common_kernel__Kernel(tc, ins, outs))
E     File "src/schedule.py:183, in schedule__run
E       n = schedule__third(k, n)
E     File "src/schedule.py:116, in schedule__third
E       n = citri_gate__excite(k, t, lambda n: dsdec_cache__copy_keys(k, n, 5, t.pe))
E     File "src/citri/gate.py:38, in citri_gate__excite
E       n, act = more(n._replace(act=n.act + 1, dve=n.dve + 3)), n.act + 1
E     File "src/schedule.py:116, in <lambda>
E       n = citri_gate__excite(k, t, lambda n: dsdec_cache__copy_keys(k, n, 5, t.pe))
E     File "src/dsdec/cache.py:10, in dsdec_cache__copy_keys
E       k.nc.vector.tensor_copy(k.a.wukT[:].rearrange("p h c -> p (h c)"), k.a.bf(bank)).then_inc(k.dve, 1)
E   Current Instruction Traceback:
E     File "test_sim_stack_loftr_citri_dsdec.py", line 1161, in test_tile_stack_loftr_citri_dsdec
E       _rtest()
E     File "test_sim_stack_loftr_citri_dsdec.py", line 867, in test_tile_stack_loftr_citri_dsdec
E       _ret = tile_stack_loftr_citri_dsdec_kernel(tc, ins, outs)
E     File "src/main.py:9, in tile_stack_loftr_citri_dsdec_kernel
E       schedule__run(common_kernel__Kernel(tc, ins, outs))
E     File "src/schedule.py:183, in schedule__run
E       n = schedule__third(k, n)
E     File "src/schedule.py:120, in schedule__third
E       common_consts__warm(k, 5, 6)
E     File "src/common/consts.py:24, in common_consts__warm
E       k.nc.tensor.matmul(k.a.f32(bank)[:, 0:128], k.a.ones5[:], k.a.ones5[:], start=True, stop=True)
1 failed
~~~

## Why

In third (src/schedule.py), turn_keys leaves the turned keys in PSUM bank 5, and copy_keys in src/dsdec/cache.py has the vector engine copy them to wukT. The warm call after excite issues tensor-engine matmuls without a wait (src/common/consts.py, lines 22 to 24); the change moves this call from bank 5 to bank 0. The changed kernel passed. With only that bank put back to 5, worker 4 raised PsumBankConflict: the tensor engine was synchronized with vector instructions through #99, while the copy was #102. The runs do not isolate the other moved waits, counts and banks.

To carry away: in these runs the warm matmuls failed on the bank from which the vector engine copied the keys, with nothing ordering the two, and held on a bank other than that of the keys.

Read before the verdict: src/schedule.py:30-109, src/citri/down.py:1-75, src/dsdec/cache.py:1-60, src/common/arena.py:1-80, src/citri/conv.py:1-50.
